# Will this change to a Trainium2 kernel pass its check?

The kernel runs 3 model parts in a row (siglip, confl, internlm) on the 8 cores of one Trainium2 chip. It is written with Tile and Bass and kept as a source tree under src/, which a build step joins into one file. The check builds it, runs it in the instruction-level simulator with the race detector on, and compares the outputs with a reference. The source before the change passes.

## The change

~~~diff
--- a/src/common/attention.py
+++ b/src/common/attention.py
@@ -52,7 +52,7 @@
 def out(nc, a, s, n, i, mix, bias, dh, rows):
     nc.vector.wait_ge(s.at_v, n + i + 1)
     nc.vector.tensor_scalar(mix(i % 2, i // 4), region(a, i, dh, rows), bias(i % 2), None, ALU.add).then_inc(s.at_x, 1)
-def run(nc, a, s, n, q, k, v, mix, bias, dh, rows, idle, ahead):
+def run(nc, a, s, n, q, k, v, mix, bias, dh, rows, idle, between):
     score(nc, a, s, n, 0, q, k)
     peak(nc, a, s, n, 0)
     power(nc, a, s, n, 0)
@@ -69,10 +69,10 @@
                 peak(nc, a, s, n, i + 2)
             turn(nc, a, s, n, i)
             keep(nc, a, s, n, i)
-        if i == COMBOS:
-            ahead()
         if i:
             weigh(nc, a, s, n, i - 1, v, dh, rows)
             if (i - 1) % 4 > 1:
                 out(nc, a, s, n, i - 1, mix, bias, dh, rows)
+        for step in between.get(i, ()):
+            step()
 
--- a/src/common/mlp.py
+++ b/src/common/mlp.py
@@ -18,12 +18,13 @@
         hooks.get(m, lambda: None)()
 def pieces(D):
     return [(u, lo, min(512, D - lo)) for u in range(2) for lo in range(0, D, 512)]
-def down(nc, a, s, h, n, D, lhs, sizes, w, ready, loaded, both, hooks, later=None):
+def steps(nc, a, s, h, n, D, lhs, sizes, w, ready, loaded, both, later=None):
     t, part, count = nc.tensor, a[f"part{h}"], len(pieces(D)) // 2
-    t.wait_ge(*loaded)
-    t.wait_ge(s.dn_act, n[1])
-    t.wait_ge(s.dn_dve, n[2])
-    for q, (u, lo, cols) in enumerate(pieces(D)):
+    def step(q, u, lo, cols):
+        if q == 0:
+            t.wait_ge(*loaded)
+            t.wait_ge(s.dn_act, n[1])
+            t.wait_ge(s.dn_dve, n[2])
         ps, dve = a.f32(2 + q % 2, cols), both and q % 2
         if q > 1:
             t.wait_ge(*((s.dn_dve, n[2] + q // 2) if dve else (s.dn_act, n[1] + (q // 2 if both else q - 1))))
@@ -36,12 +37,15 @@
         eng.wait_ge(s.dn_pe, n[0] + q + 1)
         out = part[:, u, lo : lo + cols]
         (eng.tensor_copy(out, ps) if dve else eng.copy(out, ps)).then_inc(s.dn_dve if dve else s.dn_act, 1)
+        if q % count == count - 1:
+            copies = n[1] + (q // 2 if both else q) + 1, n[2] + ((q + 1) // 2 if both else 0)
+            send = lambda: scatter(nc, a, s, h, u, D, copies)
+            send() if later is None else later.append(send)
+    return [lambda q=q, p=p: step(q, *p) for q, p in enumerate(pieces(D))]
+def down(todo, hooks):
+    for q, step in enumerate(todo):
+        step()
         hooks.get(q, lambda: None)()
-        if q % count == count - 1:
-            u and hooks.get("last", lambda: None)()
-            copies = n[1] + (q // 2 if both else q) + 1, n[2] + ((q + 1) // 2 if both else 0)
-            send = lambda u=u, copies=copies: scatter(nc, a, s, h, u, D, copies)
-            send() if later is None else later.append(send)
 def scatter(nc, a, s, h, u, D, copies):
     nc.gpsimd.wait_ge(s.dn_act, copies[0])
     nc.gpsimd.wait_ge(s.dn_dve, copies[1])
--- a/src/common/vectors.py
+++ b/src/common/vectors.py
@@ -42,8 +42,9 @@
         t.wait_ge(*load)
     for j in range(0, n, per):
         ps, k = a.f32(banks[j // per]), min(per, n - j)
-        if j // per > 1 or (j and banks[0] == banks[1]):
-            t.wait_ge(act[0], act[1] + j // per - (banks[0] != banks[1]))
+        before = [i for i in range(j // per) if banks[i] == banks[j // per]]
+        if before:
+            t.wait_ge(act[0], act[1] + before[-1] + 1)
         for i in range(k):
             x = t.matmul(ps[:, i * W : i * W + W], a["selg"][:, :], rows[:, j + i, :], start=True, stop=True, skip_group_check=True)
         x.then_inc(pe[0], 1)
--- a/src/confl/attn.py
+++ b/src/confl/attn.py
@@ -1,7 +1,7 @@
 from src.common import attention, mlp
-from src.confl import plan
+from src.confl import chain, plan
 from src.confl.config import D, DH
-def run(nc, a, s, stream, n, outs, pieces):
+def run(nc, a, s, stream, n, outs, pieces, k0):
     nc.tensor.wait_ge(s.rot_dve, 8)
     nc.tensor.wait_ge(s.rot_act, 4)
     rows = lambda hd: slice(64 * hd, 64 * hd + 64)
@@ -9,10 +9,12 @@
     k = lambda hd: a["kT"][:, 0, :]
     v = lambda c, hd: a["V"][:, c, hd * DH : hd * DH + DH]
     mix = lambda hd, h: a["mixT"][rows(hd), 0, h * 256 : h * 256 + 256]
-    out = lambda h: project(nc, a, s, stream, h, outs, tuple(x + h * y for x, y in zip(pieces, (4, 2, 2))))
-    attention.run(nc, a, s, n, q, k, v, mix, lambda hd: 0.0, DH, 64, 5, lambda: out(0))
-    out(1)
-def project(nc, a, s, stream, h, outs, pieces):
+    out = lambda h, both: project(nc, a, s, stream, h, outs, tuple(x + h * y for x, y in zip(pieces, (4, 2, 2))), both)
+    half0 = out(0, True)
+    attention.run(nc, a, s, n, q, k, v, mix, lambda hd: 0.0, DH, 64, 5, {5: half0[0:2], 6: half0[2:4]})
+    chain.collect(nc, a, s, 0, k0, 1.0)
+    mlp.down(out(1, False), {})
+def project(nc, a, s, stream, h, outs, pieces, both):
     lhs = lambda m, u: a["mixT"][:, 0, h * 256 + u * 128 : h * 256 + u * 128 + 128]
-    mlp.down(nc, a, s, h, pieces, D, lhs, [128], a["cw_o"], [(s.at_x, outs + 2 * h + 2)], stream.at(plan.WO), True, {})
+    return mlp.steps(nc, a, s, h, pieces, D, lhs, [128], a["cw_o"], [(s.at_x, outs + 2 * h + 2)], stream.at(plan.WO), both)
 
--- a/src/confl/conv.py
+++ b/src/confl/conv.py
@@ -62,5 +62,5 @@
             nc.scalar.activation(a["mixT"][:, 0, h * 256 : h * 256 + 256], a.b16(5 + h, 256), ACT.Silu, bias=vec("b_dw"), scale=vec("g_dw")).then_inc(s.cv_act, 1)
 def project(nc, a, s, stream, h, pieces, hooks):
     lhs = lambda m, u: a["mixT"][:, 0, h * 256 + u * 128 : h * 256 + u * 128 + 128]
-    mlp.down(nc, a, s, h, pieces, D, lhs, [128], a["cw_pw2"], [(s.cv_act, h + 1)], stream.at(plan.PW2), True, hooks)
+    mlp.down(mlp.steps(nc, a, s, h, pieces, D, lhs, [128], a["cw_pw2"], [(s.cv_act, h + 1)], stream.at(plan.PW2), True), hooks)
 
--- a/src/confl/ff.py
+++ b/src/confl/ff.py
@@ -8,5 +8,5 @@
 def down(nc, a, s, stream, h, f, n, pieces, load, hooks, later=None):
     lhs = lambda m, u: a[f"hid{h}"][:, m, u * 128 : u * 128 + 128]
     ready = [(s.up_act, n + m + 1) for m in range(len(FF))]
-    mlp.down(nc, a, s, h, pieces, D, lhs, FF, a[f"cw_{f}down"], ready, stream.at(load), False, hooks, later=later)
+    mlp.down(mlp.steps(nc, a, s, h, pieces, D, lhs, FF, a[f"cw_{f}down"], ready, stream.at(load), False, later), hooks)
 
--- a/src/confl/plan.py
+++ b/src/confl/plan.py
@@ -1,6 +1,7 @@
 from concourse import bass
 from src.confl.config import TAPS
-(F1UP, F1DOWN, WQ, WK, WV, WO, COS, SIN, B_F1, B_O, PW1U, PW1G, PW2, B_PW2, F2UP, F2DOWN, B_F2, NORMS) = range(15, 33)
+(F1UP, F1DOWN, WQ, WK, WV, WO, COS, SIN, B_F1, B_O, PW1U, PW1G, PW2, B_PW2, B_F2, NORMS) = range(15, 31)
+F2UP, F2DOWN = 51, 52
 ROW = {"b_f1down": (B_F1, 4), "b_o": (B_O, 5), "b_pw2": (B_PW2, 6), "b_f2down": (B_F2, 7)}
 NORM = ("f1", "a", "c", "f2", "out")
 def vectors(vec, row, ins, pid):
@@ -31,10 +32,11 @@
         put(PW1U + i, a["cw_pw1"][:, i, :, :], rows(g("w_pw1"), 8)[:, :, bass.ds(pid * 128 + 1024 * i, 128)])
     put(PW2, a["cw_pw2"][:, :, :], rows(g("w_pw2"), 1))
     row("b_pw2")
-    put(F2UP, a["cw_f2up"][:, :, :], rows(g("w_f2up"), 8))
-    put(F2DOWN, a["cw_f2down"][:, :, :], rows(g("w_f2down"), 4))
     row("b_f2down")
     for i, n in enumerate(NORM):
         for j in range(2):
             put(NORMS + 2 * i + j, a["rowL"][:, 2 * i + j, :], g(("g_", "b_")[j] + n).rearrange("(g w) -> g w", g=4))
+def load_last(nc, a, stream, ins):
+    stream.load(nc.sync, F2UP, a["cw_f2up"][:, :, :], rows(ins["confl_w_f2up"], 8))
+    stream.load(nc.sync, F2DOWN, a["cw_f2down"][:, :, :], rows(ins["confl_w_f2down"], 4))
 
--- a/src/internlm/plan.py
+++ b/src/internlm/plan.py
@@ -1,8 +1,8 @@
-FIRST = 42
-KEY = (*range(FIRST, FIRST + 6), FIRST + 7, FIRST + 15)
-VALS = (FIRST + 6, FIRST + 8, FIRST + 16, FIRST + 17)
-W = FIRST + 9
-WO = FIRST + 18
+FIRST = 40
+KEY = (*range(FIRST, FIRST + 6), FIRST + 7, FIRST + 8)
+VALS = (FIRST + 6, FIRST + 9, FIRST + 10, FIRST + 19)
+W = FIRST + 13
+WO = FIRST + 20
 KB, KQ, VB = 16, 8, 32
 def vectors(vec, row, ins):
     for t in range(2):
@@ -16,15 +16,12 @@
 def values(nc, a, stream, ins, c):
     src = ins["internlm_v_past"].rearrange("b k s e -> s (b k) e")
     stream.load(nc.sync, VALS[c], a[f"v{c}"][:, :, :], src[:, VB * c : VB * c + VB, :])
-def weights(nc, a, stream, ins):
-    lo, i = 0, W
-    for n in ("w_q", "w_k", "w_v"):
-        w = ins[f"internlm_{n}"]
+def weights(nc, a, stream, ins, which):
+    for i in which:
+        w, lo = ins[f"internlm_w_{'qkv'[i]}"], (0, 256, 384)[i]
         for t in range(2):
             out = a["iw_qkv"][:, 8 * t : 8 * t + 8, lo : lo + w.shape[1]]
-            stream.load(nc.sync, i, out, w[1024 * t : 1024 * t + 1024, :].rearrange("(p c) n -> p c n", c=8))
-            i += 1
-        lo += w.shape[1]
+            stream.load(nc.sync, W + 2 * i + t, out, w[1024 * t : 1024 * t + 1024, :].rearrange("(p c) n -> p c n", c=8))
 def last(nc, a, stream, ins):
     stream.load(nc.sync, WO, a["iw_o"][:, :, :], ins["internlm_w_o"].rearrange("(g p) n -> p g n", p=128))
 
--- a/src/prologue.py
+++ b/src/prologue.py
@@ -37,21 +37,23 @@
     wait(s.sct[1][1], 2)
     iplan.values(nc, a, stream, ins, 0)
     wait(s.sct[0][1], 3)
-    iplan.keys(nc, a, stream, ins, range(6, 7))
+    iplan.keys(nc, a, stream, ins, range(6, 8))
     wait(s.sct[1][1], 3)
     iplan.values(nc, a, stream, ins, 1)
     wait(s.gat[1], 3)
-    iplan.weights(nc, a, stream, ins)
-    iplan.keys(nc, a, stream, ins, range(7, 8))
+    iplan.values(nc, a, stream, ins, 2)
+    cplan.load_last(nc, a, stream, ins)
     wait(s.gat[1], 4)
-    iplan.values(nc, a, stream, ins, 2)
+    iplan.weights(nc, a, stream, ins, range(1))
+    wait(s.conv, 1)
+    iplan.weights(nc, a, stream, ins, range(1, 3))
     wait(s.sct[1][1], 6)
     iplan.values(nc, a, stream, ins, 3)
     iplan.last(nc, a, stream, ins)
 def columns(nc, a, s, vt, vc):
-    vectors.columns(nc, a, vt, a["rowT"], a.f32(4, vt.w), (s.vec_in3, 16 * len(vt.loads)), s.vec_pe)
-    vectors.keep(nc, a.f32(4, vt.w), a["taps"][:, :], (s.vec_pe, 3), s.vec_dve)
+    vectors.columns(nc, a, vt, a["rowT"], a.f32(0, vt.w), (s.vec_in3, 16 * len(vt.loads)), s.vec_pe)
+    vectors.keep(nc, a.f32(0, vt.w), a["taps"][:, :], (s.vec_pe, 3), s.vec_dve)
     vectors.keep(nc, a["colC"][:, 0 : vc.w], a["vecC"][:, 0 : vc.w], (s.vec_in2, 16 * len(vc.loads)), s.vec_dve)
-    for eng in (nc.scalar, nc.vector):
+    for eng in (nc.scalar, nc.vector, nc.tensor):
         eng.wait_ge(s.vec_dve, 3)
 
--- a/src/schedule.py
+++ b/src/schedule.py
@@ -31,17 +31,17 @@
     start.run(nc, a, s, stream, S("b_q"), finish)
     sattn.run(nc, a, s, stream)
     table(nc, a, ACT.Gelu_apprx_tanh, 0)
-    schain.collect(nc, a, s, 0)
     schain.settle(nc, a, s, 0)
     own.launch(nc, a, s, 0, 0, 288)
-    nc.tensor.wait_ge(s.at_x, 4)
+    prologue.columns(nc, a, s, vt, vc)
     tables.norms(nc, a, s, stream)
+    schain.collect(nc, a, s, 1)
+    schain.settle(nc, a, s, 1)
+    own.launch(nc, a, s, 1, 0, 288)
     nc.vector.wait_ge(s.tab_act, 11)
     nc.tensor.wait_ge(s.tab_act, 11)
-    prologue.columns(nc, a, s, vt, vc)
-    schain.collect(nc, a, s, 1)
     up_bias = a["vecS"][:, vs.col["b_up"] : vs.col["b_up"] + 4], S("b_up_t")
-    sff.up(nc, a, s, stream, 0, up_bias, {0: lambda: schain.settle(nc, a, s, 1), 1: lambda: own.launch(nc, a, s, 1, 0, 288)})
+    sff.up(nc, a, s, stream, 0, up_bias, {})
     tables.expand(nc, a, s, stream, a["taps"])
     cqkv.clear(nc, a, s)
     sff.down(nc, a, s, stream, 0, {})
@@ -50,32 +50,33 @@
     table(nc, a, ACT.Silu, 1)
     tables.turn(nc, a, s)
     up1 = lambda h, hooks: ff.up(nc, a, s, stream, h, "f1", 10 + 4 * h, 2, C("b_f1up"), cplan.F1UP, hooks)
-    down1 = lambda h, hooks: ff.down(nc, a, s, stream, h, "f1", 10 + 4 * h, (24 + 4 * h, 18 + 4 * h, 6), cplan.F1DOWN, hooks)
+    down1 = lambda h, hooks: ff.down(nc, a, s, stream, h, "f1", 10 + 4 * h, (24 + 4 * h, 21 + 4 * h, 3), cplan.F1DOWN, hooks)
     up1(0, {2: lambda: take(1), 3: lambda: go(1, 1, 0)})
     down1(0, {0: lambda: out(1, 1)})
     nc.tensor.wait_ge(s.tab_dve, 3)
     key(0)
     up1(1, {1: lambda: got(0, 2, 0.5), 2: lambda: go(0, 2, 1), 3: lambda: own.launch(nc, a, s, 0, 2, 256, False)})
     down1(1, {})
-    cqkv.project(nc, a, s, stream, 0, 3, (26, 6), C1, {1: lambda: got(1, 2, 0.5), 2: lambda: go(1, 2, 1)})
+    cqkv.project(nc, a, s, stream, 0, 3, (29, 3), C1, {1: lambda: got(1, 2, 0.5), 2: lambda: go(1, 2, 1)})
     out(1, 2)
     cqkv.rotate(nc, a, s, 0)
-    cqkv.project(nc, a, s, stream, 1, 3, (26, 6), C1)
+    cqkv.project(nc, a, s, stream, 1, 3, (29, 3), C1)
     table(nc, a, ACT.Exp, 2)
     cqkv.rotate(nc, a, s, 1)
     for h in range(2):
         outputs.send(nc, s, full[0], a[f"y0_{h}"][:, :], h, s.yout0)
-    attn.run(nc, a, s, stream, 8, 4, (32, 26, 6))
+    attn.run(nc, a, s, stream, 8, 4, (32, 29, 3), 3)
     table(nc, a, ACT.Sigmoid, 3)
-    for h in range(2):
-        got(h, 3, 1.0)
-        go(h, 3, 2)
-        out(h, 3)
+    go(0, 3, 2)
+    out(0, 3)
     key(1)
-    nc.tensor.wait_ge(s.dn_act, 30)
-    nc.tensor.wait_ge(s.dn_dve, 10)
+    got(1, 3, 1.0)
+    go(1, 3, 2)
+    out(1, 3)
+    key(2)
+    nc.tensor.wait_ge(s.dn_act, 35)
+    nc.tensor.wait_ge(s.dn_dve, 5)
     conv.glu(nc, a, s, stream, 0, 4, C1)
-    key(2)
     conv.glu(nc, a, s, stream, 1, 4, C1)
     table(nc, a, ACT.Silu, 4)
     nc.tensor.wait_ge(s.kt_act, 6)
@@ -86,7 +87,7 @@
     conv.norm(nc, a, s, C1)
     nc.tensor.wait_ge(s.kt_act, 10)
     for j, h in enumerate((1, 0)):
-        conv.project(nc, a, s, stream, h, (40 + 4 * j, 30 + 2 * j, 10 + 2 * j), {})
+        conv.project(nc, a, s, stream, h, (40 + 4 * j, 35 + 2 * j, 5 + 2 * j), {})
     nc.tensor.wait_ge(s.cv_dve, 4)
     for h in (1, 0):
         got(h, 4, 1.0)
@@ -94,7 +95,7 @@
         out(h, 4)
         key(6 - h)
     up2 = lambda j, h, hooks: ff.up(nc, a, s, stream, h, "f2", 18 + 4 * j, 5, C("b_f2up"), cplan.F2UP, hooks)
-    down2 = lambda j, h, hooks, later=None: ff.down(nc, a, s, stream, h, "f2", 18 + 4 * j, (48 + 4 * j, 34 + 4 * j, 14), cplan.F2DOWN, hooks, later)
+    down2 = lambda j, h, hooks, later=None: ff.down(nc, a, s, stream, h, "f2", 18 + 4 * j, (48 + 4 * j, 39 + 4 * j, 9), cplan.F2DOWN, hooks, later)
     for t in range(2):
         iqkv.fold(nc, a, s, stream, C(f"ilm_g{t}"), t)
     up2(0, 1, {})
--- a/src/siglip/attn.py
+++ b/src/siglip/attn.py
@@ -1,5 +1,5 @@
-from src.common import attention, exchange, mlp, own, vectors
-from src.siglip import plan
+from src.common import attention, exchange, mlp
+from src.siglip import chain, plan
 from src.siglip.config import D, DH
 def run(nc, a, s, stream):
     q = lambda hd, t: a["qT"][:, hd, t * 128 : t * 128 + 128]
@@ -10,21 +10,14 @@
     for sem in (s.qk_dve, s.qk_act, s.v_act, s.v_dve):
         nc.tensor.wait_ge(sem, 2)
     nc.gpsimd.wait_ge(s.v_pe, 4)
-    nc.gpsimd.wait_ge(s.res_pe, 2)
     exchange.credit(nc, s, s.free, *(a[n][:] for n in ("recv0", "recv1", "hall0", "hall1")))
     nc.gpsimd.wait_ge(s.free, exchange.ARRIVE)
-    nc.tensor.wait_ge(s.res_act, 2)
-    attention.run(nc, a, s, 0, q, k, v, mix, bias, DH, 0, 5, lambda: project(nc, a, s, stream, 0))
-    project(nc, a, s, stream, 1)
-    loaded = [stream.at(i) for i in (plan.BO, plan.BD, plan.GM, plan.BM)]
-    vectors.spread(nc, a, (4, 7, 4, 7), a["brow"][:, 0:4, :], a["normS"], loaded, (s.tab_pe, 0), (s.tab_act, 0))
-    nc.tensor.wait_ge(s.tab_act, 4)
-    nc.vector.wait_ge(s.res_act, 2)
-    nc.vector.wait_ge(s.tab_act, 4)
-    for h in range(2):
-        own.prepare(nc, a, h, a["normS"][:, 0, :])
-def project(nc, a, s, stream, h):
+    half0 = project(nc, a, s, stream, 0, True)
+    attention.run(nc, a, s, 0, q, k, v, mix, bias, DH, 0, 5, {5: half0[0:2], 6: half0[2:4], 7: half0[4:6]})
+    chain.collect(nc, a, s, 0)
+    mlp.down(project(nc, a, s, stream, 1, False), {})
+def project(nc, a, s, stream, h, both):
     lhs = lambda m, u: a["mixT"][:, m, h * 256 + u * 128 : h * 256 + u * 128 + 128]
     ready = [(s.at_x, 2 * h + 1), (s.at_x, 2 * h + 2)]
-    mlp.down(nc, a, s, h, (6 * h, 3 * h, 3 * h), D, lhs, [128, 128], a["sw_o"], ready, stream.at(plan.WO), True, {})
+    return mlp.steps(nc, a, s, h, (6 * h, 3 * h, 3 * h), D, lhs, [128, 128], a["sw_o"], ready, stream.at(plan.WO), both)
 
--- a/src/siglip/entry.py
+++ b/src/siglip/entry.py
@@ -1,5 +1,7 @@
 from concourse import bass, mybir
+from src.common import own, vectors
 from src.common.rsqrt import rsqrt
+from src.siglip import plan
 from src.siglip.config import EPS, K, W
 ALU = mybir.AluOpType
 CUT = 5
@@ -38,17 +40,25 @@
     nc.scalar.copy(out[:, 0:CUT, :], view(0, CUT)).then_inc(s.n1_act, 1)
     nc.vector.wait_ge(s.n1_pe, 2 * t + 2)
     nc.vector.tensor_copy(out[:, CUT:K, :], view(2, K - CUT)).then_inc(s.n1_evd, 1)
+def norms(nc, a, s, stream):
+    nc.tensor.wait_ge(s.n1_act, 4)
+    nc.tensor.wait_ge(s.n1_evd, 4)
+    loaded = [stream.at(i) for i in (plan.BO, plan.BD, plan.GM, plan.BM)]
+    vectors.spread(nc, a, range(4), a["brow"][:, 0:4, :], a["normS"], loaded, (s.tab_pe, 0), (s.tab_act, 0))
 def residual_load(nc, a, s, ins, pid):
     for t in range(4):
         nc.gpsimd.dma_start(out=a["x64"][16 * t : 16 * t + 16, :], in_=ins["siglip_x"][bass.ds(pid * 16 + 128 * t, 16), :]).then_inc(s.res_in, 16)
 def residual(nc, a, s):
     nc.tensor.wait_ge(s.res_in, 64)
-    nc.tensor.wait_ge(s.qk_act, 2)
+    nc.tensor.wait_ge(s.tab_act, 4)
     for h in range(2):
-        ps, r = a.f32(5 + h, W), slice(32 * h, 32 * h + 32)
+        ps, r = a.f32(h, W), slice(32 * h, 32 * h + 32)
         for g in range(4):
             i = nc.tensor.matmul(ps[32 * g : 32 * g + 32, :], a["ident"][r, r], a["x64"][r, W * g : W * g + W], start=True, stop=True, skip_group_check=True)
         i.then_inc(s.res_pe, 1)
         nc.scalar.wait_ge(s.res_pe, h + 1)
         nc.scalar.copy(a["xown"][:, h, 0:W], ps).then_inc(s.res_act, 1)
+    nc.vector.wait_ge(s.res_act, 2)
+    for h in range(2):
+        own.prepare(nc, a, h, a["normS"][:, 0, :])
 
--- a/src/siglip/ff.py
+++ b/src/siglip/ff.py
@@ -11,5 +11,5 @@
     lhs = lambda m, u: a[f"hid{h}"][0 : FF[m], m, u * 128 : u * 128 + 128]
     ready = [(s.up_act, 5 * h + m + 1) for m in range(5)]
     nc.tensor.wait_ge(*stream.at(plan.DOWN_T))
-    mlp.down(nc, a, s, h, (12 + 6 * h, 6 + 6 * h, 6), D, lhs, FF, a["sw_down"], ready, stream.at(plan.DOWN), False, hooks)
+    mlp.down(mlp.steps(nc, a, s, h, (12 + 6 * h, 9 + 6 * h, 3), D, lhs, FF, a["sw_down"], ready, stream.at(plan.DOWN), False), hooks)
 
--- a/src/siglip/qkv.py
+++ b/src/siglip/qkv.py
@@ -10,8 +10,9 @@
         x = nc.gpsimd.memset(a[n][64:128, :, :], 0.0)
     x.then_inc(s.zero, 1)
 def fold(nc, a, s, stream):
-    t, w, ps, bias = nc.tensor, a["sw_qkv"], a.f32(0, 6), a["biasA"]
+    t, w, ps, bias = nc.tensor, a["sw_qkv"], a.f32(2, 6), a["biasA"]
     t.wait_ge(s.col_act, 1)
+    t.wait_ge(s.n1_evd, 1)
     for i in range(3):
         t.wait_ge(*stream.at(plan.WQ + i))
         for hd in range(HEADS):
@@ -32,7 +33,7 @@
     x.then_inc(s.fold_k, 1)
 def biases(nc, a, s, rows):
     nc.vector.wait_ge(s.fold_pe, 1)
-    nc.vector.tensor_tensor(a["qkvb"][0:DH, :], a.f32(0, 6)[0:DH, :], rows[0:DH, 0:6], ALU.add).then_inc(s.fold_dve, 1)
+    nc.vector.tensor_tensor(a["qkvb"][0:DH, :], a.f32(2, 6)[0:DH, :], rows[0:DH, 0:6], ALU.add).then_inc(s.fold_dve, 1)
 def keys(nc, a, s, h):
     t, h1, w = nc.tensor, a["h1"], a["sg_qkv"]
     t.wait_ge(s.n1_act, 2 * h + 2)
@@ -62,6 +63,7 @@
     t, h1, w = nc.tensor, a["h1"], a["sg_qkv"]
     t.wait_ge(s.fold_w, 2)
     t.wait_ge(s.fold_dve, 1)
+    t.wait_ge(s.res_act, 2)
     for u in range(4):
         ps = a.f32(u, QKV)
         for c in range(K):
--- a/src/siglip/start.py
+++ b/src/siglip/start.py
@@ -3,6 +3,8 @@
     for pair in range(2):
         for j in range(2):
             entry.statistics(nc, a, 2 * pair + j, stream.at(plan.X0 + 2 * pair + j))
+        if pair:
+            qkv.biases(nc, a, s, rows)
         entry.normalize(nc, a, s, pair)
         if pair == 0:
             qkv.scale(nc, a, s, stream, 0)
@@ -12,12 +14,12 @@
         if pair == 0:
             qkv.scale_k(nc, a, s, stream)
             finish()
+            qkv.fold(nc, a, s, stream)
         else:
             qkv.scale(nc, a, s, stream, 2)
+            entry.norms(nc, a, s, stream)
         qkv.keys(nc, a, s, pair)
-    qkv.fold(nc, a, s, stream)
-    qkv.biases(nc, a, s, rows)
+    entry.residual(nc, a, s)
     qkv.keep(nc, a, s)
     qkv.values(nc, a, s)
-    entry.residual(nc, a, s)
 
~~~

## Review

The diff reorders src/schedule.py around prologue.columns, tables.norms and schain.collect, and moves siglip's spread to entry.norms. Which calls stand before and after each moved call in src/schedule.py?

~~~text
$ cat -n src/schedule.py | sed -n '1,80p'
1	from concourse import mybir
2	from src import prologue
3	from src.common import outputs, own, plan, vectors
4	from src.common.arena import Arena
5	from src.common.sems import Sems
6	from src.common.stream import Stream
7	from src.common.warm import table, warm
8	from src.confl import attn, chain, conv, ff, tables
9	from src.confl import plan as cplan
10	from src.confl import qkv as cqkv
11	from src.internlm import keys, mix, scores, spread
12	from src.internlm import qkv as iqkv
13	from src.siglip import attn as sattn
14	from src.siglip import chain as schain
15	from src.siglip import ff as sff
16	from src.siglip import start
17	ACT = mybir.ActivationFunctionType
18	BF = mybir.dt.bfloat16
19	def blocks(nc, a, s, stream, vs, vc, vt, full):
20	    S, C = (lambda n: a["vecS"][:, vs.col[n] :]), (lambda n: a["vecC"][:, vc.col[n] :])
21	    C1 = lambda n: C(n)[:, 0:1]
22	    key = lambda c: keys.chunk(nc, a, s, stream, c, (4, 7))
23	    got = lambda h, k, factor: chain.collect(nc, a, s, h, k, factor)
24	    take = lambda h: chain.handover(nc, a, s, h, 1, 288)
25	    go = lambda h, k, n: chain.settle(nc, a, s, h, k, n)
26	    out = lambda h, k: own.launch(nc, a, s, h, k, 256)
27	    def finish():
28	        vectors.keep(nc, a.f32(7, vs.w), a["vecS"][:, 0 : vs.w], (s.vec_pe, 2), s.vec_dve)
29	        for eng in (nc.scalar, nc.vector, nc.tensor):
30	            eng.wait_ge(s.vec_dve, 1)
31	    start.run(nc, a, s, stream, S("b_q"), finish)
32	    sattn.run(nc, a, s, stream)
33	    table(nc, a, ACT.Gelu_apprx_tanh, 0)
34	    schain.collect(nc, a, s, 0)
35	    schain.settle(nc, a, s, 0)
36	    own.launch(nc, a, s, 0, 0, 288)
37	    nc.tensor.wait_ge(s.at_x, 4)
38	    tables.norms(nc, a, s, stream)
39	    nc.vector.wait_ge(s.tab_act, 11)
40	    nc.tensor.wait_ge(s.tab_act, 11)
41	    prologue.columns(nc, a, s, vt, vc)
42	    schain.collect(nc, a, s, 1)
43	    up_bias = a["vecS"][:, vs.col["b_up"] : vs.col["b_up"] + 4], S("b_up_t")
44	    sff.up(nc, a, s, stream, 0, up_bias, {0: lambda: schain.settle(nc, a, s, 1), 1: lambda: own.launch(nc, a, s, 1, 0, 288)})
45	    tables.expand(nc, a, s, stream, a["taps"])
46	    cqkv.clear(nc, a, s)
47	    sff.down(nc, a, s, stream, 0, {})
48	    sff.up(nc, a, s, stream, 1, up_bias, {3: lambda: take(0), 4: lambda: go(0, 1, 0)})
49	    sff.down(nc, a, s, stream, 1, {1: lambda: out(0, 1)})
50	    table(nc, a, ACT.Silu, 1)
51	    tables.turn(nc, a, s)
52	    up1 = lambda h, hooks: ff.up(nc, a, s, stream, h, "f1", 10 + 4 * h, 2, C("b_f1up"), cplan.F1UP, hooks)
53	    down1 = lambda h, hooks: ff.down(nc, a, s, stream, h, "f1", 10 + 4 * h, (24 + 4 * h, 18 + 4 * h, 6), cplan.F1DOWN, hooks)
54	    up1(0, {2: lambda: take(1), 3: lambda: go(1, 1, 0)})
55	    down1(0, {0: lambda: out(1, 1)})
56	    nc.tensor.wait_ge(s.tab_dve, 3)
57	    key(0)
58	    up1(1, {1: lambda: got(0, 2, 0.5), 2: lambda: go(0, 2, 1), 3: lambda: own.launch(nc, a, s, 0, 2, 256, False)})
59	    down1(1, {})
60	    cqkv.project(nc, a, s, stream, 0, 3, (26, 6), C1, {1: lambda: got(1, 2, 0.5), 2: lambda: go(1, 2, 1)})
61	    out(1, 2)
62	    cqkv.rotate(nc, a, s, 0)
63	    cqkv.project(nc, a, s, stream, 1, 3, (26, 6), C1)
64	    table(nc, a, ACT.Exp, 2)
65	    cqkv.rotate(nc, a, s, 1)
66	    for h in range(2):
67	        outputs.send(nc, s, full[0], a[f"y0_{h}"][:, :], h, s.yout0)
68	    attn.run(nc, a, s, stream, 8, 4, (32, 26, 6))
69	    table(nc, a, ACT.Sigmoid, 3)
70	    for h in range(2):
71	        got(h, 3, 1.0)
72	        go(h, 3, 2)
73	        out(h, 3)
74	    key(1)
75	    nc.tensor.wait_ge(s.dn_act, 30)
76	    nc.tensor.wait_ge(s.dn_dve, 10)
77	    conv.glu(nc, a, s, stream, 0, 4, C1)
78	    key(2)
79	    conv.glu(nc, a, s, stream, 1, 4, C1)
80	    table(nc, a, ACT.Silu, 4)
~~~

Line 41 shows prologue.columns used to follow tables.norms and the tab_act 11 wait; the change puts it ahead of both. The diff also rewrites the bank wait inside src/common/vectors.py. What do spread, columns and keep read, write, wait on and increment there?

~~~text
$ cat -n src/common/vectors.py | sed -n '1,65p'
1	class Vectors:
2	    def __init__(self):
3	        self.n, self.w, self.col, self.loads, self.cuts = 0, 0, {}, [], []
4	    def add(self, name, ap, k=1, blocks=1, starts=(0,)):
5	        n = ap.shape[0]
6	        self.col[name] = self.w
7	        self.loads.append((self.n, n, ap))
8	        for b in range(blocks):
9	            m = n // blocks
10	            for c in range(k):
11	                self.cuts += [(self.w, self.n + b * m + c, m // k, k, p) for p in starts]
12	                self.w += 1
13	        self.n += n
14	class Columns:
15	    def __init__(self):
16	        self.w, self.col, self.loads = 0, {}, []
17	    def add(self, name, ap, k=1):
18	        self.col[name] = self.w
19	        self.loads.append((self.w, k, ap))
20	        self.w += k
21	def load_columns(eng, vec, tile, sem):
22	    for lo, k, ap in vec.loads:
23	        eng.dma_start(out=tile[:, lo : lo + k], in_=ap.rearrange("(p k) -> p k", k=k)).then_inc(sem, 16)
24	def load(eng, vec, row, sem):
25	    for lo, n, ap in vec.loads:
26	        eng.dma_start(out=row[:, lo : lo + n], in_=ap.rearrange("(r n) -> r n", r=1)).then_inc(sem, 16)
27	def columns(nc, a, vec, row, ps, loaded, sem, part=slice(None)):
28	    t, one = nc.tensor, a["ident"][0:1, 0:1]
29	    if not part.start:
30	        t.matmul(ps, a["ident"][:, :], a["sel"][:, 0, 16:17].broadcast_to([128, vec.w]), start=True, stop=True, skip_group_check=True)
31	    t.wait_ge(*loaded)
32	    for w, lo, n, k, p in vec.cuts[part]:
33	        x = t.matmul(ps[p : p + n, w : w + 1], row[:, lo : lo + (n - 1) * k + 1 : k], one, start=True, stop=True, skip_group_check=True)
34	    x.then_inc(sem, 1)
35	def keep(nc, ps, out, ready, sem):
36	    nc.vector.wait_ge(*ready)
37	    nc.vector.tensor_copy(out, ps).then_inc(sem, 1)
38	def spread(nc, a, banks, rows, out, loaded, pe, act):
39	    t, n, W = nc.tensor, rows.shape[1], rows.shape[2]
40	    per = 512 // W
41	    for load in loaded:
42	        t.wait_ge(*load)
43	    for j in range(0, n, per):
44	        ps, k = a.f32(banks[j // per]), min(per, n - j)
45	        if j // per > 1 or (j and banks[0] == banks[1]):
46	            t.wait_ge(act[0], act[1] + j // per - (banks[0] != banks[1]))
47	        for i in range(k):
48	            x = t.matmul(ps[:, i * W : i * W + W], a["selg"][:, :], rows[:, j + i, :], start=True, stop=True, skip_group_check=True)
49	        x.then_inc(pe[0], 1)
50	        nc.scalar.wait_ge(pe[0], pe[1] + j // per + 1)
51	        nc.scalar.copy(out[:, j : j + k, :], ps[:, 0 : k * W].rearrange("p (i w) -> p i w", i=k)).then_inc(act[0], 1)
~~~

The diff gives spread range(4) in src/siglip/entry.py and rewrites its bank wait, and moves column scratch from bank 4 to 0. Which banks, counts and semaphores do the calls of spread and the lines with f32, tab_act, tab_pe or res_act use across src/?

~~~text
$ grep -rnE 'spread\(|tab_act|tab_pe|res_act|res_pe|normS|a\.f32\(|a\.b16\(' src
src/prologue.py:21:    ps, loaded = a.f32(7, vs.w), (s.vec_in, 16 * len(vs.loads))
src/prologue.py:52:    vectors.columns(nc, a, vt, a["rowT"], a.f32(4, vt.w), (s.vec_in3, 16 * len(vt.loads)), s.vec_pe)
src/prologue.py:53:    vectors.keep(nc, a.f32(4, vt.w), a["taps"][:, :], (s.vec_pe, 3), s.vec_dve)
src/schedule.py:28:        vectors.keep(nc, a.f32(7, vs.w), a["vecS"][:, 0 : vs.w], (s.vec_pe, 2), s.vec_dve)
src/schedule.py:39:    nc.vector.wait_ge(s.tab_act, 11)
src/schedule.py:40:    nc.tensor.wait_ge(s.tab_act, 11)
src/schedule.py:107:    def last_spread():
src/internlm/mix.py:6:    t, ps = nc.tensor, a.f32(7, 256)
src/internlm/mix.py:26:            x = t.matmul(a.f32(bank), a["mixI"][:, g * 128 : g * 128 + 128], a["iw_o"][:, g, cols], start=g == 0, stop=g == 1)
src/internlm/mix.py:30:        (eng.tensor_copy if n % 2 else eng.copy)(part[:, cols], a.f32(bank)).then_inc(sem, 1)
src/internlm/mix.py:39:    t, ps, recv = nc.tensor, a.f32(6, 256), flat(a["recv1"])
src/internlm/spread.py:17:    nc.tensor.matmul(a.f32(BANK, 1), a["gsum"][:, :], a["mv"][:, 1, 0:1], start=True, stop=True).then_inc(s.il_pe, 1)
src/internlm/spread.py:21:    v.tensor_scalar(tot[:, 1:2], a.f32(BANK, 1), -1.0 / 256, -EPS, ALU.mult, ALU.add)
src/internlm/scores.py:8:    t, ps = nc.tensor, a.f32(2, 256)
src/internlm/scores.py:22:    t.transpose(a.b16(6, B), a["vT"][:, :], a["ident"][:, :]).then_inc(s.il_pe, 1)
src/internlm/scores.py:24:    nc.scalar.copy(a["vN"][:, :], a.b16(6, B)).then_inc(s.il_act, 1)
src/internlm/scores.py:27:        x = t.transpose(a.f32(3, 256)[:, g * 128 : g * 128 + 128], a["sT"][:, g * 128 : g * 128 + 128], a["ident32"][:, :])
src/internlm/scores.py:33:    v, sc = a.f32(3, 256).rearrange("p (g s) -> p g s", g=2), nc.scalar
src/internlm/scores.py:58:    pt = a.b16(4, 256)
src/internlm/qkv.py:32:    nc.scalar.copy(a["vT"][:, :], a.f32(7, B)).then_inc(s.il_act, 1)
src/internlm/qkv.py:46:    turn(nc, a, by_group(a.f32(0, 2 * B)), by_group(a["it1"][:, :]), q).then_inc(s.il_dve, 1)
src/internlm/qkv.py:48:    turn(nc, a, a.f32(1, B), a["it2"][:, 0:B], a["rot"][:, :])
src/internlm/keys.py:8:        ps, n = a.b16(banks[i]), 2 * c + i
src/internlm/keys.py:17:        src = a.b16(banks[i]).rearrange("p (r b q) -> p b q r", r=GROUP, b=plan.KB)
src/common/warm.py:4:        nc.tensor.matmul(a.f32(bank), a["ident"][:, :], zeros, start=True, stop=True, skip_group_check=True)
src/common/mlp.py:10:        ps = a.f32((n + m) % 2, 256)
src/common/mlp.py:27:        ps, dve = a.f32(2 + q % 2, cols), both and q % 2
src/common/plan.py:44:    yield chain(86272, 94464, ("normS", BF, 128, 4, 288), ("normL", BF, 128, 8, 256))
src/common/vectors.py:38:def spread(nc, a, banks, rows, out, loaded, pe, act):
src/common/vectors.py:44:        ps, k = a.f32(banks[j // per]), min(per, n - j)
src/common/own.py:8:    t, ps, recv, sel = nc.tensor, a.f32(BANK + h, W), a[f"recv{h}"], a["sel"]
src/common/own.py:22:    v.scalar_tensor_tensor(x, a.f32(BANK + h, W), factor, x, ALU.mult, ALU.add)
src/common/own.py:34:    nc.tensor.matmul(a.f32(BANK + h, 2), a["gsum"][:, :], a["mv"][:, h, :], start=True, stop=True).then_inc(s.own_pe[h], 1)
src/common/own.py:36:    v, ps, tot = nc.vector, a.f32(BANK + h, 2), a["tot"][:, h, :]
src/common/attention.py:11:    nc.tensor.matmul(a.f32(i % 2), q(i % 2, i // 2), k(i % 2), start=True, stop=True).then_inc(s.at_s, 1)
src/common/attention.py:14:    nc.vector.tensor_reduce(a["sm"][:, i % 4, 0:1], a.f32(i % 2), AX.X, ALU.max, negate=True).then_inc(s.at_m, 1)
src/common/attention.py:20:    nc.scalar.activation(a["P"][:, i % 3, :], a.f32(i % 2), ACT.Exp, bias=sm[:, 0:1], accum_out=sm[:, 1:2]).then_inc(s.at_e, 1)
src/common/attention.py:30:    t, P, ps = nc.tensor, a["P"][:, i % 3, :], a.f32(5 + i % 2)
src/common/attention.py:41:    nc.scalar.copy(a["PT"][:, i % 2, :], a.f32(5 + i % 2)).then_inc(s.at_c, 1)
src/common/sems.py:4:v_act v_dve res_pe res_act vec_in cst_dve vec_pe vec_dve rot_pe rot_dve
(85 lines in all)
~~~

The spread of lines 38-51 copies on Activation; W 288 makes one row per bank, so range(4) is banks 0 to 3. Line 44 of src/common/plan.py puts normS and normL in one byte range, and normS is now written before the attention. Which tiles share bytes with normS, taps, brow, x64, xown and the reordered weights?

~~~text
$ cat -n src/common/plan.py | sed -n '1,80p'
1	from concourse import mybir
2	BF, F = mybir.dt.bfloat16, mybir.dt.float32
3	SLAB = 208896
4	def chain(o, end, *items):
5	    out = {}
6	    for name, dtype, *shape in items:
7	        n = 4 if dtype == F else 2
8	        for s in shape[1:]:
9	            n *= s
10	        out[name] = (o, shape, dtype)
11	        o += -(-n // 32) * 32
12	    assert o <= end, (items[0][0], o, end)
13	    return out
14	def constants():
15	    yield chain(0, 2176, ("ident", BF, 128, 128), ("sel", BF, 128, 2, 32), ("gsum", F, 128, 128), ("selg", BF, 4, 128),
16	                ("perm", BF, 128, 128), ("fold", F, 128, 32), ("ident32", F, 128, 128), ("junk", F, 128, 8), ("ones", F, 128, 1))
17	    yield chain(2176, 11072, ("biasA", BF, 128, 9), ("gainA", F, 128, 9), ("colC", BF, 128, 96), ("vecS", F, 128, 64),
18	                ("vecC", F, 128, 96), ("taps", F, 128, 17), ("brow", BF, 4, 8, 288), ("qkvb", F, 128, 6), ("biasL", BF, 128, 4, 256))
19	def owner():
20	    both = lambda name, dtype, n: ((name + "0", dtype, 128, n), (name + "1", dtype, 128, n))
21	    yield chain(11072, 22528, ("xown", F, 128, 2, 288), *both("xn", BF, 288), *both("tmp", F, 288), ("normO", BF, 128, 2, 256),
22	                *both("hsend", BF, 288), ("st", F, 128, 2, 6), ("mv", F, 128, 2, 2), ("tot", F, 128, 2, 4), ("nw", F, 128, 2, 2, 4),
23	                *both("y0_", BF, 288), *both("y1_", BF, 256), ("y2", BF, 128, 256))
24	def exchange():
25	    both = lambda name, *shape: ((name + "0", BF, *shape), (name + "1", BF, *shape))
26	    yield chain(22528, 55296, *both("hall", 128, 8, 288), *both("part", 128, 2, 1152), *both("recv", 128, 2, 1152), *both("hid", 128, 5, 256))
27	    yield chain(22528, 50176, ("h1", BF, 128, 9, 512), ("xnat", BF, 128, 4, 1152), ("xn1_0", BF, 128, 1152), ("xn1_1", BF, 128, 1152),
28	                ("st1", F, 128, 4, 3, 6), ("mv1", F, 128, 4, 2), ("nx1", F, 128, 2, 2), ("nw1", F, 128, 2, 2, 2), ("x64", BF, 64, 1152))
29	    yield chain(50176, 55296, ("y2all", BF, 128, 8, 256))
30	def scratch():
31	    yield chain(55296, 67776, ("qT", BF, 128, 2, 512), ("kT", BF, 128, 2, 512), ("V", BF, 128, 4, 144), ("P", BF, 128, 3, 512),
32	                ("PT", BF, 128, 2, 512), ("mixT", BF, 128, 2, 512), ("sm", F, 128, 4, 4))
33	    yield chain(55296, 67776, ("rowS", BF, 1, 5632))
34	    yield chain(67776, 86272, ("cs", BF, 128, 2, 4, 32), ("cexp", BF, 128, 8, 128), ("cosT", BF, 128, 512), ("sinT", BF, 128, 512),
35	                ("swap", BF, 128, 128), ("diag", BF, 128, 15, 128), ("uT", BF, 128, 526), ("qraw", BF, 128, 512), ("kraw", BF, 128, 512),
36	                ("vraw", BF, 128, 2, 256), ("rt", F, 128, 2, 256), ("sig", F, 128, 2, 256), ("cst", F, 128, 4, 6), ("cmv", F, 128, 4, 2),
37	                ("csq", F, 128, 2, 4), ("ctot", F, 128, 2, 4), ("cstall", F, 128, 8, 8), ("cn", BF, 128, 4, 128))
38	    yield chain(68288, 70336, ("inverse", BF, 128, 3, 128))
39	    yield chain(77536, 86272, ("rowL", BF, 4, 10, 256))
40	    yield chain(67776, 86272, ("it1", F, 128, 256), ("it2", F, 128, 128), ("rot", F, 128, 128), ("prod", F, 128, 256), ("vT", BF, 128, 128),
41	                ("vN", BF, 128, 128), ("qI", BF, 128, 128, 2), ("sT", F, 128, 256), ("im", F, 128, 4), ("isum", F, 128, 8),
42	                ("iP", F, 128, 2, 128), ("iPb", BF, 128, 2, 128), ("idiag", BF, 128, 2, 128), ("iPT", BF, 128, 128, 2), ("mixI", BF, 128, 256))
43	def weights():
44	    yield chain(86272, 94464, ("normS", BF, 128, 4, 288), ("normL", BF, 128, 8, 256))
45	    yield chain(94880, 128480, ("sw_qkv", BF, 128, 3, 9, 144), ("sw_o", BF, 128, 2, 1152), ("sw_up", BF, 128, 9, 538), ("sw_down", BF, 128, 5, 1152))
46	    yield chain(94464, 102656, ("v0", BF, 128, 32, 128))
47	    yield chain(102656, 110848, ("v1", BF, 128, 32, 128))
48	    yield chain(112096, 128480, ("v2", BF, 128, 32, 128), ("v3", BF, 128, 32, 128))
49	    yield chain(128480, 175584, ("cw_f1up", BF, 128, 8, 512), ("cw_f1down", BF, 128, 4, 1024), ("cw_qkv", BF, 128, 3, 8, 128), ("cw_o", BF, 128, 1, 1024),
50	                ("cw_pw1", BF, 128, 2, 8, 128), ("cw_pw2", BF, 128, 1, 1024), ("cw_f2up", BF, 128, 8, 512), ("cw_f2down", BF, 128, 4, 1024))
51	    yield chain(128480, 144864, ("iw_qkv", BF, 128, 16, 512))
52	    yield chain(144864, 153056, ("iw_o", BF, 128, 2, 2048))
53	    yield chain(175584, SLAB, ("kTc", BF, 128, 128, 128))
54	    yield chain(191968, 208352, ("rowT", BF, 1, 2048), ("sg_qkv", BF, 128, 3, 9, 144))
55	def tables():
56	    for part in (constants, owner, exchange, scratch, weights):
57	        yield from part()
~~~

The bank list shows mlp on banks 0 to 3 and attention on 0, 1, 5 and 6. Fold now uses bank 2, spread uses banks 0 to 3 and residual banks 0 and 1. Which banks do the other siglip projections in src/siglip/qkv.py use, and what waits stand on each?

~~~text
$ cat -n src/siglip/qkv.py | sed -n '1,80p'
1	from concourse import mybir
2	from src.siglip import plan
3	from src.siglip.config import DH, HEADS, K, QKV, SCALE
4	ALU = mybir.AluOpType
5	ACT = mybir.ActivationFunctionType
6	BANKS = (4, 7, 5, 6)
7	def clear(nc, a, s):
8	    nc.gpsimd.wait_ge(s.vec_pe, 2)
9	    for n in ("sw_o", "qT", "kT", "mixT"):
10	        x = nc.gpsimd.memset(a[n][64:128, :, :], 0.0)
11	    x.then_inc(s.zero, 1)
12	def fold(nc, a, s, stream):
13	    t, w, ps, bias = nc.tensor, a["sw_qkv"], a.f32(0, 6), a["biasA"]
14	    t.wait_ge(s.col_act, 1)
15	    for i in range(3):
16	        t.wait_ge(*stream.at(plan.WQ + i))
17	        for hd in range(HEADS):
18	            out = ps[0:DH, 2 * i + hd : 2 * i + hd + 1]
19	            for c in range(K):
20	                x = t.matmul(out, w[:, i, c, hd * DH : hd * DH + DH], bias[:, c : c + 1], start=c == 0, stop=c == K - 1, skip_group_check=True)
21	    x.then_inc(s.fold_pe, 1)
22	def scale(nc, a, s, stream, i):
23	    nc.vector.wait_ge(s.col_act, 1)
24	    nc.vector.wait_ge(*stream.at(plan.WQ + i))
25	    gain = a["gainA"][:, :].unsqueeze(2).broadcast_to([128, K, QKV])
26	    nc.vector.tensor_tensor(a["sg_qkv"][:, i, :, :], a["sw_qkv"][:, i, :, :], gain, ALU.mult).then_inc(s.fold_w, 1)
27	def scale_k(nc, a, s, stream):
28	    nc.scalar.wait_ge(s.col_act, 1)
29	    nc.scalar.wait_ge(*stream.at(plan.WK))
30	    for c in range(K):
31	        x = nc.scalar.activation(a["sg_qkv"][:, 1, c, :], a["sw_qkv"][:, 1, c, :], ACT.Copy, scale=a["gainA"][:, c : c + 1])
32	    x.then_inc(s.fold_k, 1)
33	def biases(nc, a, s, rows):
34	    nc.vector.wait_ge(s.fold_pe, 1)
35	    nc.vector.tensor_tensor(a["qkvb"][0:DH, :], a.f32(0, 6)[0:DH, :], rows[0:DH, 0:6], ALU.add).then_inc(s.fold_dve, 1)
36	def keys(nc, a, s, h):
37	    t, h1, w = nc.tensor, a["h1"], a["sg_qkv"]
38	    t.wait_ge(s.n1_act, 2 * h + 2)
39	    t.wait_ge(s.n1_evd, 2 * h + 2)
40	    for g in range(4):
41	        i, hd = g // 2, g % 2
42	        t.wait_ge(*((s.fold_w, 1), (s.fold_k, 1))[i])
43	        ps = a.f32(BANKS[g])[0:DH, h * 256 : h * 256 + 256]
44	        for c in range(K):
45	            x = t.matmul(ps, w[:, i, c, hd * DH : hd * DH + DH], h1[:, c, h * 256 : h * 256 + 256], start=c == 0, stop=c == K - 1, skip_group_check=True)
46	        x.then_inc(s.qk_pe, 1)
47	def keep(nc, a, s):
48	    nc.vector.wait_ge(s.fold_dve, 1)
49	    for eng in (nc.vector, nc.scalar, nc.tensor):
50	        eng.wait_ge(s.zero, 1)
51	    for g in range(4):
52	        i, hd = g // 2, g % 2
53	        ps, b = a.f32(BANKS[g])[0:DH, :], a["qkvb"][0:DH, g : g + 1]
54	        if i:
55	            nc.scalar.wait_ge(s.fold_dve, 1)
56	            nc.scalar.wait_ge(s.qk_pe, 5 + g)
57	            nc.scalar.activation(a["kT"][0:DH, hd, :], ps, ACT.Identity, bias=b).then_inc(s.qk_act, 1)
58	        else:
59	            nc.vector.wait_ge(s.qk_pe, 5 + g)
60	            nc.vector.tensor_scalar(a["qT"][0:DH, hd, :], ps, b, SCALE, ALU.add, ALU.mult).then_inc(s.qk_dve, 1)
61	def values(nc, a, s):
62	    t, h1, w = nc.tensor, a["h1"], a["sg_qkv"]
63	    t.wait_ge(s.fold_w, 2)
64	    t.wait_ge(s.fold_dve, 1)
65	    for u in range(4):
66	        ps = a.f32(u, QKV)
67	        for c in range(K):
68	            x = t.matmul(ps, h1[:, c, u * 128 : u * 128 + 128], w[:, 2, c, :], start=c == 0, stop=c == K - 1)
69	        x.then_inc(s.v_pe, 1)
70	        eng, sem = ((nc.scalar, s.v_act), (nc.vector, s.v_dve))[u % 2]
71	        eng.wait_ge(s.v_pe, u + 1)
72	        (eng.tensor_copy if u % 2 else eng.copy)(a["V"][:, u, 0:QKV], ps).then_inc(sem, 1)
~~~

The reads showed x64 beside h1, not on it (28), rowT and sg_qkv under kTc (53-54), fold moved to bank 2, keys on 4, 7, 5, 6 and values on 0 to 3. The hunk in src/siglip/entry.py adds norms and moves residual to banks 0 and 1. Which banks do the transposes of each pair write, and does a wait order them after biases has read bank 2?

~~~text
$ cat -n src/siglip/entry.py | sed -n '1,56p'
1	from concourse import bass, mybir
2	from src.common.rsqrt import rsqrt
3	from src.siglip.config import EPS, K, W
4	ALU = mybir.AluOpType
5	CUT = 5
6	def statistics(nc, a, t, loaded):
7	    v, x, st = nc.vector, a["xnat"][:, t, :], a["st1"][:, t, :, :]
8	    v.wait_ge(*loaded)
9	    for i in range(3):
10	        v.bn_stats(st[:, i, :], x[:, i * 384 : i * 384 + 384])
11	    v.drain()
12	    v.bn_aggr(a["mv1"][:, t, :], st)
13	def normalize(nc, a, s, pair):
14	    v, mv, nx = nc.vector, a["mv1"], a["nx1"][:, pair, :]
15	    v.drain()
16	    v.tensor_scalar(nx, mv[:, 2 * pair : 2 * pair + 2, 1], -1.0, -EPS, ALU.mult, ALU.add)
17	    r = rsqrt(v, nx, a["nw1"][:, pair, :, :])
18	    v.drain()
19	    for j in range(2):
20	        t = 2 * pair + j
21	        if pair:
22	            v.wait_ge(s.n1_pe, 2 * j + 2)
23	        v.tensor_scalar(a[f"xn1_{j}"][:, :], a["xnat"][:, t, :], mv[:, t, 0:1], r[:, j : j + 1], ALU.subtract, ALU.mult).then_inc(s.n1_dve, 1)
24	def turn(nc, a, s, t):
25	    p, xn = nc.tensor, a[f"xn1_{t % 2}"][:, :].rearrange("r (p c) -> r c p", c=K)
26	    p.wait_ge(s.n1_dve, t + 1)
27	    for first, last, b, sem in ((0, CUT, 0, s.n1_act), (CUT, K, 2, s.n1_evd)):
28	        if t > 1:
29	            p.wait_ge(sem, t - 1)
30	        for c in range(first, last):
31	            o = (c - first) * 128
32	            i = p.transpose(a.b16(b + t % 2)[:, o : o + 128], xn[:, c, :], a["ident"][:, :])
33	        i.then_inc(s.n1_pe, 1)
34	def keep(nc, a, s, t):
35	    out = a["h1"][:, :, t * 128 : t * 128 + 128]
36	    view = lambda b, n: a.b16(b + t % 2)[:, 0 : n * 128].rearrange("p (c t) -> p c t", c=n)
37	    nc.scalar.wait_ge(s.n1_pe, 2 * t + 1)
38	    nc.scalar.copy(out[:, 0:CUT, :], view(0, CUT)).then_inc(s.n1_act, 1)
39	    nc.vector.wait_ge(s.n1_pe, 2 * t + 2)
40	    nc.vector.tensor_copy(out[:, CUT:K, :], view(2, K - CUT)).then_inc(s.n1_evd, 1)
41	def residual_load(nc, a, s, ins, pid):
42	    for t in range(4):
43	        nc.gpsimd.dma_start(out=a["x64"][16 * t : 16 * t + 16, :], in_=ins["siglip_x"][bass.ds(pid * 16 + 128 * t, 16), :]).then_inc(s.res_in, 16)
44	def residual(nc, a, s):
45	    nc.tensor.wait_ge(s.res_in, 64)
46	    nc.tensor.wait_ge(s.qk_act, 2)
47	    for h in range(2):
48	        ps, r = a.f32(5 + h, W), slice(32 * h, 32 * h + 32)
49	        for g in range(4):
50	            i = nc.tensor.matmul(ps[32 * g : 32 * g + 32, :], a["ident"][r, r], a["x64"][r, W * g : W * g + W], start=True, stop=True, skip_group_check=True)
51	        i.then_inc(s.res_pe, 1)
52	        nc.scalar.wait_ge(s.res_pe, h + 1)
53	        nc.scalar.copy(a["xown"][:, h, 0:W], ps).then_inc(s.res_act, 1)
~~~

Transposes of even t write banks 0 and 2, odd t banks 1 and 3 (27-33); turn waits n1_dve, which normalize sets after biases, so bank 2 is ordered. Spread now reads selg and brow earlier, and loads are reordered in src/prologue.py. What does that file load or build, on which queue, and behind which waits?

~~~text
$ cat -n src/prologue.py | sed -n '1,60p'
1	from src.common import consts, vectors
2	from src.common.exchange import ARRIVE
3	from src.confl import plan as cplan
4	from src.internlm import plan as iplan
5	from src.siglip import entry, qkv
6	from src.siglip import plan as splan
7	def first(nc, a, s, stream, ins, vs, vc, vt):
8	    splan.vectors(vs, ins)
9	    vectors.load(nc.scalar, vs, a["rowS"], s.vec_in)
10	    splan.load(nc, a, stream, ins)
11	    consts.make(nc, a, s)
12	    nc.sync.wait_ge(*stream.at(splan.WV))
13	    splan.load_rest(nc, a, s, stream, ins)
14	    pid = nc.sync.partition_id()
15	    cplan.load(nc, a, stream, ins, pid)
16	    cplan.vectors(vc, vt, ins, pid)
17	    iplan.vectors(vc, vt, ins)
18	    vectors.load(nc.sync, vt, a["rowT"], s.vec_in3)
19	    vectors.load_columns(nc.sync, vc, a["colC"], s.vec_in2)
20	    nc.tensor.wait_ge(s.con_dve, 1)
21	    ps, loaded = a.f32(7, vs.w), (s.vec_in, 16 * len(vs.loads))
22	    vectors.columns(nc, a, vs, a["rowS"], ps, loaded, s.vec_pe, slice(0, 18))
23	    nc.scalar.wait_ge(s.vec_pe, 1)
24	    nc.scalar.copy(a["biasA"][:, :], ps[:, 0:9])
25	    nc.scalar.copy(a["gainA"][:, :], ps[:, 9:18]).then_inc(s.col_act, 1)
26	    qkv.clear(nc, a, s)
27	    entry.residual_load(nc, a, s, ins, nc.gpsimd.partition_id())
28	    nc.tensor.wait_ge(s.col_act, 1)
29	    vectors.columns(nc, a, vs, a["rowS"], ps, loaded, s.vec_pe, slice(18, None))
30	def later(nc, a, s, stream, ins):
31	    wait = lambda sem, n: nc.sync.wait_ge(sem, ARRIVE * n)
32	    wait(s.gat[0], 1)
33	    iplan.keys(nc, a, stream, ins, range(3))
34	    wait(s.sct[0][1], 2)
35	    nc.sync.wait_ge(s.vec_pe, 3)
36	    iplan.keys(nc, a, stream, ins, range(3, 6))
37	    wait(s.sct[1][1], 2)
38	    iplan.values(nc, a, stream, ins, 0)
39	    wait(s.sct[0][1], 3)
40	    iplan.keys(nc, a, stream, ins, range(6, 7))
41	    wait(s.sct[1][1], 3)
42	    iplan.values(nc, a, stream, ins, 1)
43	    wait(s.gat[1], 3)
44	    iplan.weights(nc, a, stream, ins)
45	    iplan.keys(nc, a, stream, ins, range(7, 8))
46	    wait(s.gat[1], 4)
47	    iplan.values(nc, a, stream, ins, 2)
48	    wait(s.sct[1][1], 6)
49	    iplan.values(nc, a, stream, ins, 3)
50	    iplan.last(nc, a, stream, ins)
51	def columns(nc, a, s, vt, vc):
52	    vectors.columns(nc, a, vt, a["rowT"], a.f32(4, vt.w), (s.vec_in3, 16 * len(vt.loads)), s.vec_pe)
53	    vectors.keep(nc, a.f32(4, vt.w), a["taps"][:, :], (s.vec_pe, 3), s.vec_dve)
54	    vectors.keep(nc, a["colC"][:, 0 : vc.w], a["vecC"][:, 0 : vc.w], (s.vec_in2, 16 * len(vc.loads)), s.vec_dve)
55	    for eng in (nc.scalar, nc.vector):
56	        eng.wait_ge(s.vec_dve, 3)
~~~

The prologue puts every load on nc.sync or nc.scalar except residual_load; PE waits con_dve 1 at line 20, and spread reads selg with no wait of its own (41-48). Spread now runs before the attention, so: where is selg built, behind which semaphore, and which banks do the spread callers and BANK constants name?

~~~text
$ grep -rnE '"selg"|spread\(|BANKS? =|con_dve|cst_dve|PSUM|"last"|region\(|dn_(act|dve), [0-9]|brow"|\.conv\b' src
src/prologue.py:20:    nc.tensor.wait_ge(s.con_dve, 1)
src/schedule.py:75:    nc.tensor.wait_ge(s.dn_act, 30)
src/schedule.py:76:    nc.tensor.wait_ge(s.dn_dve, 10)
src/schedule.py:107:    def last_spread():
src/internlm/mix.py:34:    sem, rounds = ((s.sct[1][0], 7), (s.sct[1][1], 7), (s.conv, 2), (s.free, 2))[n]
src/internlm/spread.py:7:BANK = 6
src/common/arena.py:5:BANKS = 8
src/common/mlp.py:38:        (eng.tensor_copy(out, ps) if dve else eng.copy(out, ps)).then_inc(s.dn_dve if dve else s.dn_act, 1)
src/common/mlp.py:41:            u and hooks.get("last", lambda: None)()
src/common/consts.py:6:    ident, sel, gsum, selg, perm, fold = (a[n] for n in ("ident", "sel", "gsum", "selg", "perm", "fold"))
src/common/consts.py:25:    v.tensor_copy(sel[:, 1, 16:32], fold[:, 0:16]).then_inc(s.con_dve, 1)
src/common/plan.py:15:    yield chain(0, 2176, ("ident", BF, 128, 128), ("sel", BF, 128, 2, 32), ("gsum", F, 128, 128), ("selg", BF, 4, 128),
src/common/plan.py:18:                ("vecC", F, 128, 96), ("taps", F, 128, 17), ("brow", BF, 4, 8, 288), ("qkvb", F, 128, 6), ("biasL", BF, 128, 4, 256))
src/common/vectors.py:38:def spread(nc, a, banks, rows, out, loaded, pe, act):
src/common/vectors.py:48:            x = t.matmul(ps[:, i * W : i * W + W], a["selg"][:, :], rows[:, j + i, :], start=True, stop=True, skip_group_check=True)
src/common/own.py:6:BANK = 5
src/common/attention.py:42:def region(a, i, dh, rows):
src/common/attention.py:48:    po = region(a, i, dh, rows)[:, c0 : c0 + 128]
src/common/attention.py:54:    nc.vector.tensor_scalar(mix(i % 2, i // 4), region(a, i, dh, rows), bias(i % 2), None, ALU.add).then_inc(s.at_x, 1)
src/common/sems.py:2:at_c at_v at_x con_pool con_dve col_act fin fin1 fin2 fin3 res_in
src/common/sems.py:4:v_act v_dve res_pe res_act vec_in cst_dve vec_pe vec_dve rot_pe rot_dve
src/common/sems.py:9:REMOTE = ["gat0", "gat1", "sct00", "sct01", "sct10", "sct11", "conv", "yout0", "yout1", "yout2", "last", "free"]
src/confl/tables.py:35:    vectors.spread(nc, a, (4, 7, 4, 7), a["rowL"][:, 0:8, :], a["normL"], loaded, (s.tab_pe, 4), (s.tab_act, 4))
src/confl/tables.py:37:    vectors.spread(nc, a, (4,), a["rowL"][:, 8:10, :], a["normO"], (), (s.tab_pe, 8), (s.tab_act, 8))
src/confl/tables.py:38:    vectors.spread(nc, a, (7, 7), a["brow"][:, 4:8, 0:256], a["biasL"], (), (s.tab_pe, 9), (s.tab_act, 9))
src/confl/plan.py:20:    row = lambda n: put(ROW[n][0], a["brow"][:, ROW[n][1], 0:256], g(n).rearrange("(g w) -> g w", g=4))
src/confl/conv.py:40:    v.tensor_tensor(mv[:, :, 1], mv[:, :, 1], sq, ALU.add).then_inc(s.cst_dve, 1)
src/confl/conv.py:41:    nc.gpsimd.wait_ge(s.cst_dve, 1)
src/confl/conv.py:42:    exchange.gather(nc, s, a["cstall"][:, :, :], mv[:, :, :].rearrange("p t z -> p (t z)"), s.conv)
src/confl/conv.py:45:    v.wait_ge(s.conv, ARRIVE)
src/siglip/attn.py:20:    vectors.spread(nc, a, (4, 7, 4, 7), a["brow"][:, 0:4, :], a["normS"], loaded, (s.tab_pe, 0), (s.tab_act, 0))
src/siglip/plan.py:29:        put(i, a["brow"][:, i - BO, :], g(n).rearrange("(g w) -> g w", g=4))
src/siglip/qkv.py:6:BANKS = (4, 7, 5, 6)
~~~

Spread's callers outside siglip are src/confl/tables.py 35-38, and own uses BANK 5 (own.py:6); those lines did not show selg's build, left open against con_dve. The diff puts projection steps on banks 2 and 3 inside attention and own's collect of half 0, on bank 5, right after. Which banks do scores, transposes, region and idle use, and which waits release them?

~~~text
$ cat -n src/common/attention.py | sed -n '1,80p'
1	from concourse import mybir
2	from src.common.warm import warm
3	ALU = mybir.AluOpType
4	ACT = mybir.ActivationFunctionType
5	AX = mybir.AxisListType
6	COMBOS = 8
7	PV = ((2, 3), (4, 7))
8	def score(nc, a, s, n, i, q, k):
9	    if n + i > 1:
10	        nc.tensor.wait_ge(s.at_e, n + i - 1)
11	    nc.tensor.matmul(a.f32(i % 2), q(i % 2, i // 2), k(i % 2), start=True, stop=True).then_inc(s.at_s, 1)
12	def peak(nc, a, s, n, i):
13	    nc.vector.wait_ge(s.at_s, n + i + 1)
14	    nc.vector.tensor_reduce(a["sm"][:, i % 4, 0:1], a.f32(i % 2), AX.X, ALU.max, negate=True).then_inc(s.at_m, 1)
15	def power(nc, a, s, n, i):
16	    sm = a["sm"][:, i % 4, :]
17	    nc.scalar.wait_ge(s.at_m, n + i + 1)
18	    if n + i > 2:
19	        nc.scalar.wait_ge(s.at_t, n + i - 2)
20	    nc.scalar.activation(a["P"][:, i % 3, :], a.f32(i % 2), ACT.Exp, bias=sm[:, 0:1], accum_out=sm[:, 1:2]).then_inc(s.at_e, 1)
21	def scale(nc, a, s, n, i):
22	    v, sm = nc.vector, a["sm"][:, i % 4, :]
23	    v.wait_ge(s.at_e, n + i + 1)
24	    v.reciprocal(sm[:, 2:3], sm[:, 1:2])
25	    v.drain()
26	    if n + i > 2:
27	        v.wait_ge(s.at_t, n + i - 2)
28	    v.tensor_scalar(a["inverse"][:, i % 3, :], a["ident"][:, :], sm[:, 2:3], None, ALU.mult).then_inc(s.at_p, 1)
29	def turn(nc, a, s, n, i):
30	    t, P, ps = nc.tensor, a["P"][:, i % 3, :], a.f32(5 + i % 2)
31	    t.wait_ge(s.at_p, n + i + 1)
32	    if n + i > 1:
33	        t.wait_ge(s.at_c, n + i - 1)
34	    for c in range(4):
35	        x = t.matmul(ps[:, c * 128 : c * 128 + 128], P[:, c * 128 : c * 128 + 128], a["inverse"][:, i % 3, :], start=True, stop=True, skip_group_check=True)
36	    x.then_inc(s.at_t, 1)
37	def keep(nc, a, s, n, i):
38	    nc.scalar.wait_ge(s.at_t, n + i + 1)
39	    if n + i > 1:
40	        nc.scalar.wait_ge(s.at_v, n + i - 1)
41	    nc.scalar.copy(a["PT"][:, i % 2, :], a.f32(5 + i % 2)).then_inc(s.at_c, 1)
42	def region(a, i, dh, rows):
43	    lo = rows * (i % 2)
44	    return a.bank[PV[i // 4][i % 2]][lo : lo + dh, 0:256]
45	def weigh(nc, a, s, n, i, v, dh, rows):
46	    nc.tensor.wait_ge(s.at_c, n + i + 1)
47	    c0 = (i // 2 % 2) * 128
48	    po = region(a, i, dh, rows)[:, c0 : c0 + 128]
49	    for c in range(4):
50	        x = nc.tensor.matmul(po, v(c, i % 2), a["PT"][:, i % 2, c * 128 : c * 128 + 128], start=c == 0, stop=c == 3, skip_group_check=True)
51	    x.then_inc(s.at_v, 1)
52	def out(nc, a, s, n, i, mix, bias, dh, rows):
53	    nc.vector.wait_ge(s.at_v, n + i + 1)
54	    nc.vector.tensor_scalar(mix(i % 2, i // 4), region(a, i, dh, rows), bias(i % 2), None, ALU.add).then_inc(s.at_x, 1)
55	def run(nc, a, s, n, q, k, v, mix, bias, dh, rows, idle, ahead):
56	    score(nc, a, s, n, 0, q, k)
57	    peak(nc, a, s, n, 0)
58	    power(nc, a, s, n, 0)
59	    score(nc, a, s, n, 1, q, k)
60	    peak(nc, a, s, n, 1)
61	    warm(nc, a, idle, PV[0][0])
62	    for i in range(COMBOS + 1):
63	        if i < COMBOS:
64	            if i + 1 < COMBOS:
65	                power(nc, a, s, n, i + 1)
66	            scale(nc, a, s, n, i)
67	            if i + 2 < COMBOS:
68	                score(nc, a, s, n, i + 2, q, k)
69	                peak(nc, a, s, n, i + 2)
70	            turn(nc, a, s, n, i)
71	            keep(nc, a, s, n, i)
72	        if i == COMBOS:
73	            ahead()
74	        if i:
75	            weigh(nc, a, s, n, i - 1, v, dh, rows)
76	            if (i - 1) % 4 > 1:
77	                out(nc, a, s, n, i - 1, mix, bias, dh, rows)
~~~

PV (7) puts region's first half in banks 2 and 3, the second in 4 and 7; out i=3 precedes step 5, whose PE start waits at_x, and in siglip weigh of i=7 waits at_c 8, clearing banks 5 and 6. Load indices are renumbered in two plans, src/confl/plan.py and src/internlm/plan.py, so how does Stream, which schedule.py:6 imports, map an index to a semaphore and guard reuse?

~~~text
$ cat -n src/common/stream.py | sed -n '1,40p'
1	RING = 16
2	class Stream:
3	    def __init__(self, tc):
4	        self.ring = [tc.alloc_semaphore(f"load{i}") for i in range(RING)]
5	    def at(self, i):
6	        return self.ring[i % RING], 16 * (i // RING + 1)
7	    def load(self, eng, i, out, in_):
8	        if i >= RING:
9	            eng.wait_ge(self.ring[i % RING], 16 * (i // RING))
10	        eng.dma_start(out=out, in_=in_).then_inc(self.ring[i % RING], 16)
~~~

RING is 16 and load i waits for load i-16 on its queue (8-9), so the renumbering of issue order 40 to 60 keeps each slot in order. Open: selg's build against con_dve (consts.py:25), the ready waits of mlp, key(2) now close behind key(1), and dn counts. Which lines set and wait for these?

~~~text
$ grep -rnE 'selg|kt_act|kt_pe|in ready|ready\[|con_pool|xown|a\.bank\[|s\.dn_|def (prepare|collect|steps|glu)' src
src/schedule.py:75:    nc.tensor.wait_ge(s.dn_act, 30)
src/schedule.py:76:    nc.tensor.wait_ge(s.dn_dve, 10)
src/schedule.py:81:    nc.tensor.wait_ge(s.kt_act, 6)
src/schedule.py:87:    nc.tensor.wait_ge(s.kt_act, 10)
src/internlm/mix.py:38:def collect(nc, a, s):
src/internlm/scores.py:31:    return a.bank[1][:, 256:258]
src/internlm/qkv.py:24:    t.wait_ge(s.kt_act, 16)
src/internlm/qkv.py:29:            x = t.matmul(a.bank[bank][:, lo : lo + B], w, tokens.tile(a["hall1"], c, 1), start=c == 0, stop=c == K - 1)
src/internlm/keys.py:10:            t.wait_ge(s.kt_act, n - 1)
src/internlm/keys.py:14:        x.then_inc(s.kt_pe, 1)
src/internlm/keys.py:15:    nc.scalar.wait_ge(s.kt_pe, 2 * c + 2)
src/internlm/keys.py:18:        nc.scalar.copy(turned[:, :, :, GROUP * i : GROUP * i + GROUP], src).then_inc(s.kt_act, 1)
src/common/mlp.py:24:    t.wait_ge(s.dn_act, n[1])
src/common/mlp.py:25:    t.wait_ge(s.dn_dve, n[2])
src/common/mlp.py:29:            t.wait_ge(*((s.dn_dve, n[2] + q // 2) if dve else (s.dn_act, n[1] + (q // 2 if both else q - 1))))
src/common/mlp.py:32:                t.wait_ge(*ready[m] if q == 0 else ready[-1])
src/common/mlp.py:34:        i.then_inc(s.dn_pe, 1)
src/common/mlp.py:36:        eng.wait_ge(s.dn_pe, n[0] + q + 1)
src/common/mlp.py:38:        (eng.tensor_copy(out, ps) if dve else eng.copy(out, ps)).then_inc(s.dn_dve if dve else s.dn_act, 1)
src/common/mlp.py:46:    nc.gpsimd.wait_ge(s.dn_act, copies[0])
src/common/mlp.py:47:    nc.gpsimd.wait_ge(s.dn_dve, copies[1])
src/common/consts.py:6:    ident, sel, gsum, selg, perm, fold = (a[n] for n in ("ident", "sel", "gsum", "selg", "perm", "fold"))
src/common/consts.py:9:    p.affine_select(ident[:, :], ident[:, :], [[-1, 128]], ALU.is_equal, 0.0, base=0, channel_multiplier=1).then_inc(s.con_pool, 1)
src/common/consts.py:12:    v.wait_ge(s.con_pool, 1)
src/common/consts.py:16:    v.tensor_copy(selg[:, :].rearrange("p (g t) -> p g t", g=4), ident[0:4, 0:4].unsqueeze(2).broadcast_to([4, 4, 32]))
src/common/plan.py:15:    yield chain(0, 2176, ("ident", BF, 128, 128), ("sel", BF, 128, 2, 32), ("gsum", F, 128, 128), ("selg", BF, 4, 128),
src/common/plan.py:21:    yield chain(11072, 22528, ("xown", F, 128, 2, 288), *both("xn", BF, 288), *both("tmp", F, 288), ("normO", BF, 128, 2, 256),
src/common/vectors.py:48:            x = t.matmul(ps[:, i * W : i * W + W], a["selg"][:, :], rows[:, j + i, :], start=True, stop=True, skip_group_check=True)
src/common/own.py:15:def prepare(nc, a, h, bias, factor=1.0):
src/common/own.py:16:    x = a["xown"][:, h, 0 : bias.shape[1]]
src/common/own.py:19:    v, x = nc.vector, a["xown"][:, h, 0:W]
src/common/own.py:27:    v.bn_stats(st, a["xown"][:, h, 0:W])
src/common/own.py:45:    v.scalar_tensor_tensor(tmp, a["xown"][:, h, 0:W], mean, gain, ALU.subtract, ALU.mult)
src/common/attention.py:44:    return a.bank[PV[i // 4][i % 2]][lo : lo + dh, 0:256]
src/common/sems.py:2:at_c at_v at_x con_pool con_dve col_act fin fin1 fin2 fin3 res_in
src/common/sems.py:6:cv_act sent kt_pe kt_act il_pe il_dve il_act il_sq fold_dve il_fold
src/confl/chain.py:4:def collect(nc, a, s, h, k, factor):
src/confl/chain.py:8:    v, t, x, y, ps = nc.vector, nc.tensor, a["xown"][:, h, :], a[f"y0_{h}"], a.f32(own.BANK + h, Ws)
src/confl/chain.py:28:    v, x, tmp, (gain, bias) = nc.vector, a["xown"][:, h, 0:W], a[f"tmp{h}"][:, 0:W], norm(a, 4)
src/confl/conv.py:12:def glu(nc, a, s, stream, h, arrived, vec):
(44 lines in all)
~~~

The grep closed three: selg is written at consts.py:16 before con_dve at 25, mlp.py:32 waits ready in q 0, keys.py:10 waits kt_act n-1; dn waits were printed too. Left: key(2) now precedes glu(0), after key(1) as before. Which banks do glu's matmuls in src/confl/conv.py (line 12 on) write, and what waits release them?

~~~text
$ cat -n src/confl/conv.py | sed -n '10,62p'
10	GLU = ((0, 1), (2, 3))
11	CV = (4, 7, 0, 1)
12	def glu(nc, a, s, stream, h, arrived, vec):
13	    t, hall, w = nc.tensor, a[f"hall{h}"], a["cw_pw1"]
14	    t.wait_ge(s.gat[h], ARRIVE * arrived)
15	    for i in (1, 0):
16	        t.wait_ge(*stream.at(plan.PW1U + i))
17	        for c in range(K):
18	            x = t.matmul(a.f32(GLU[h][i], 256), w[:, i, c, :], tokens.half(hall, c), start=c == 0, stop=c == K - 1)
19	        x.then_inc(s.glu_pe, 1)
20	    nc.scalar.wait_ge(s.glu_pe, 2 * h + 1)
21	    nc.scalar.activation(a["sig"][:, h, :], a.f32(GLU[h][1], 256), ACT.Sigmoid, bias=vec("b_gate")).then_inc(s.glu_act, 1)
22	    nc.vector.wait_ge(s.glu_act, h + 1)
23	    nc.vector.wait_ge(s.glu_pe, 2 * h + 2)
24	    nc.vector.scalar_tensor_tensor(a["uT"][:, 7 + 256 * h : 263 + 256 * h], a.f32(GLU[h][0], 256), vec("b_u"), a["sig"][:, h, :], ALU.add, ALU.mult).then_inc(s.glu_dve, 1)
25	def taps(nc, a, s):
26	    p, v = nc.tensor, nc.vector
27	    for t in range(4):
28	        p.wait_ge(s.glu_dve, 2 if t else 1)
29	        for j in range(TAPS):
30	            x = p.matmul(a.f32(CV[t], 128), a["uT"][:, t * 128 + j : t * 128 + j + 128], a["diag"][:, j, :], start=j == 0, stop=j == TAPS - 1)
31	        x.then_inc(s.cv_pe, 1)
32	        v.wait_ge(s.cv_pe, t + 1)
33	        v.bn_stats(a["cst"][:, t, :], a.f32(CV[t], 128))
34	        v.drain()
35	        v.bn_aggr(a["cmv"][:, t, :], a["cst"][:, t, :])
36	    mv, sq = a["cmv"], a["csq"][:, 0, :]
37	    v.drain()
38	    v.tensor_tensor(sq, mv[:, :, 0], mv[:, :, 0], ALU.mult)
39	    v.drain()
40	    v.tensor_tensor(mv[:, :, 1], mv[:, :, 1], sq, ALU.add).then_inc(s.cst_dve, 1)
41	    nc.gpsimd.wait_ge(s.cst_dve, 1)
42	    exchange.gather(nc, s, a["cstall"][:, :, :], mv[:, :, :].rearrange("p t z -> p (t z)"), s.conv)
43	def norm(nc, a, s, vec):
44	    v, tot, sq = nc.vector, a["ctot"], a["csq"][:, 0, :]
45	    v.wait_ge(s.conv, ARRIVE)
46	    v.tensor_reduce(tot[:, :, :], a["cstall"][:, :, :].rearrange("p r (t z) -> p z t r", z=2), AX.X, ALU.add)
47	    v.drain()
48	    v.tensor_scalar(tot[:, :, :], tot[:, :, :], 0.125, None, ALU.mult)
49	    v.drain()
50	    v.tensor_tensor(sq, tot[:, 0, :], tot[:, 0, :], ALU.mult)
51	    v.drain()
52	    v.scalar_tensor_tensor(tot[:, 1, :], sq, EPS, tot[:, 1, :], ALU.subtract, ALU.subtract)
53	    rs = rsqrt(v, tot[:, 1, :], a["csq"])
54	    v.drain()
55	    for t in range(4):
56	        h = t // 2
57	        v.tensor_scalar(a["cn"][:, t, :], a.f32(CV[t], 128), tot[:, 0, t : t + 1], rs[:, t : t + 1], ALU.subtract, ALU.mult).then_inc(s.cv_dve, 1)
58	        nc.tensor.wait_ge(s.cv_dve, t + 1)
59	        nc.tensor.transpose(a.b16(5 + h, 256)[:, (t % 2) * 128 : (t % 2) * 128 + 128], a["cn"][:, t, :], a["ident"][:, :]).then_inc(s.cv_tr, 1)
60	        if t % 2:
61	            nc.scalar.wait_ge(s.cv_tr, t + 1)
62	            nc.scalar.activation(a["mixT"][:, 0, h * 256 : h * 256 + 256], a.b16(5 + h, 256), ACT.Silu, bias=vec("b_dw"), scale=vec("g_dw")).then_inc(s.cv_act, 1)
~~~

The last result showed glu on banks 0 to 3 (conv.py:10, 18), so key(2) on banks 4 and 7 before it opens no clash, and norm waits s.conv for ARRIVE as the new weights load does. Unread and still open: start.py 9-11, the rest of tables.py, own and siglip chain bodies. Does the check agree with a pass?

## Verdict

1. The change moves normS's spread and own.prepare before siglip's attention, puts residual ahead of keep and values in siglip's start, moves half 0's projection steps from attention's last pass to earlier ones (5 to 7 in siglip, 5 and 6 in confl), and reorders columns, keys and loads.
2. Bank 2: fold waits n1_evd 1. biases reads the bank before normalize sets the n1_dve that turn awaits (entry.py:23-26). norms waits n1_act 4 and n1_evd 4, residual waits tab_act 4, values waits res_act 2 and fold_dve.
3. spread, vectors.py:38-51: range(4) needs no reuse wait; for (4,7,4,7) and (7,7) the new formula gives the old counts. selg precedes con_dve (consts.py:16, 25; prologue.py:20).
4. Credits: x64 is now guarded by v_pe 4, since values first waits res_act 2.
5. Banks 2 and 3 in attention: region leaves them after out i=3, and mlp.py:32 waits at_x. Banks 4 and 7 are freed by half 1's ready waits, so the dropped at_x 4 wait is covered. Bank 5 is free after at_c 8. Bank 0 after columns is guarded by PE's vec_dve 3.
6. Counts: siglip 9/3, 15/3, 21/3; conformer 29/3, 35/5, 39/9, matching glu's 35 and 5.
7. Loads: order 40 to 60 keeps RING's guard. f2up and f2down share no bytes; v2 and iw_qkv wait for gat[1] 3 and 4.
8. key(2): keys.py:10 waits kt_act; glu uses 0 to 3.
9. Open but likely harmless: start.py 9-11, tables.py and own bodies. The greatest risk, bank 2, comes out ordered.

Forecast: passes.

## The check

~~~text
tile_stack_siglip_confl_internlm.py: 41 modules, 1446 lines
Relative error of output 0 in the simulator: 3.649e-03
Relative error of output 1 in the simulator: 4.975e-03
Relative error of output 2 in the simulator: 6.490e-03
1 passed
~~~

## What the pass rests on

The check passed with three outputs compared, so the ordering of banks 0 and 1 between spread, residual and values held. PE's wait for tab_act 4 in residual looks decisive, but keys of pair 1 stand between spread and residual on PE. Does the race detector judge by ordering edges or by simulated overlap in time?

~~~text
$ grep -rnE '[Rr]ace' docs
(library or docs, not printed)
~~~

The forecast needs the queue between spread and residual as the changed kernel has it. Which calls stand in src/siglip/start.py now, between norms, keys and residual, and where do turn and keep stand?

~~~text
$ grep -rnE 'entry\.|qkv\.|for |if |else' src/siglip/start.py
3:    for pair in range(2):
4:        for j in range(2):
5:            entry.statistics(nc, a, 2 * pair + j, stream.at(plan.X0 + 2 * pair + j))
6:        if pair:
7:            qkv.biases(nc, a, s, rows)
8:        entry.normalize(nc, a, s, pair)
9:        if pair == 0:
10:            qkv.scale(nc, a, s, stream, 0)
11:        for j in range(2):
12:            entry.turn(nc, a, s, 2 * pair + j)
13:            entry.keep(nc, a, s, 2 * pair + j)
14:        if pair == 0:
15:            qkv.scale_k(nc, a, s, stream)
17:            qkv.fold(nc, a, s, stream)
18:        else:
19:            qkv.scale(nc, a, s, stream, 2)
20:            entry.norms(nc, a, s, stream)
21:        qkv.keys(nc, a, s, pair)
22:    entry.residual(nc, a, s)
23:    qkv.keep(nc, a, s)
24:    qkv.values(nc, a, s)
~~~

start.py shows norms at 20, then keys at 21, then residual at 22, with turn and keep at 12-13 ahead of norms. What does the library state about how a RaceCondition is found?

~~~text
$ grep -rnE 'RaceCondition|race_detect|vector.?clock|happens.before|[Rr]ace detector' lib/concourse
(library or docs, not printed)
~~~

The lines from lib/concourse were not printed, so they did not show whether the race detector judges by ordering edges or by time. start.py 20-22 puts keys between norms and residual, and keys' printed waits name no spread copy. Does the run without residual's tab_act wait name banks 0 and 1 as racing?

In src/siglip/entry.py residual holds PE until tab_act reaches 4, so Activation has copied banks 0 to 3 of spread into normS. The change put both users on banks 0 and 1. Between them PE runs only keys(1), whose waits are on n1_act, n1_evd, fold_w and fold_k, and residual's res_in wait concerns the load. Without tab_act 4, nothing read orders Activation's copy of normS rows 0 and 1 before PE's residual matmuls overwrite banks 0 and 1, so the race detector should report a data race there.

~~~diff
--- a/src/siglip/entry.py
+++ b/src/siglip/entry.py
@@ -50,7 +50,6 @@
         nc.gpsimd.dma_start(out=a["x64"][16 * t : 16 * t + 16, :], in_=ins["siglip_x"][bass.ds(pid * 16 + 128 * t, 16), :]).then_inc(s.res_in, 16)
 def residual(nc, a, s):
     nc.tensor.wait_ge(s.res_in, 64)
-    nc.tensor.wait_ge(s.tab_act, 4)
     for h in range(2):
         ps, r = a.f32(h, W), slice(32 * h, 32 * h + 32)
         for g in range(4):
~~~

Data race: the simulator should stop with RaceCondition between PE's residual matmul writing PSUM bank 0, or bank 1, and Activation's spread copy reading that bank in src/common/vectors.py line 52 or nearby.

~~~text
tile_stack_siglip_confl_internlm.py: 41 modules, 1445 lines
E   concourse.bass_interp.WorkerRaceCondition: Worker process crashed during simulation: 1 (exit code 1), 2 (exit code 1), 3 (exit code 1), 4 (exit code 1), 5 (exit code 1), 6 (exit code 1), 7 (exit code 1), 8 (exit code 1)
E   Worker 1 raised bass_rust.PsumBankConflict: PSUM bank conflict (core 0): PE WRITE(bank0) and the earlier Activation READ(bank0) both use PSUM bank 0, partitions 0-31, and nothing orders them: the earlier instruction is Activation instruction #23 and engine PE is only synchronized with Activation instructions through #22. Two engines may not access one 2048-byte PSUM bank within the same 32-partition quadrant at the same time, reads included and whether or not their bytes overlap (here partitions 0-127 on Activation and 0-31 on PE): the bank is one single-ported RAM per partition and the hardware does not arbitrate. On trn2 the NEFF runs to completion and NRT reports TRAINIUM_NC_ERROR_TYPE_PSUM_COLLISION (NRT_EXEC_COMPLETED_WITH_ERR, code 1004), a colliding read can return corrupted data and a colliding Activation or DVE write is mostly dropped; measured for every pairing of a PE write, an Activation read or write and a DVE read or write in one block, clean across quadrants and across banks. Order the two with a semaphore wait, or put them on different banks. (neuron-cc's schedule
E   Prior Instruction I-679 : ACT TensorCopy wait:S[tab_pe]>=1 out=[dt.bfloat16@timed_kernel/normS_190_set:[[1152, 128], [1, 288]]] in=[dt.float32@bank0_set:[[512, 128], [1, 288]]]  update:S[tab_act]++1 layer=timed_kernel
E   Current Instruction I-732 :  PE Matmult wait:S[res_in]>=64 out=[dt.float32@bank0_set:[[512, 32], [1, 288]]] in=[dt.bfloat16@timed_kernel/x64_145_set:[[1152, 32], [1, 288]], dt.bfloat16@timed_kernel/ident_94_set:[[128, 32], [1, 32]]] start_tensor_calc=True stop_tensor_calc=True tile_size=(32, 32) tile_position=(0, 0)  layer=timed_kernel
E   Prior READ AP: PhysicalAccessPattern(ap=[[512, 128], [1, 288]], offset=0, dtype=dt.float32, dynamic_ap_info=None, memref='bank0', memsetref='bank0_set', shape_register=None, bass_ap=None)
E   Current WRITE AP: PhysicalAccessPattern(ap=[[512, 32], [1, 288]], offset=0, dtype=dt.float32, dynamic_ap_info=None, memref='bank0', memsetref='bank0_set', shape_register=None, bass_ap=None)
E   Prior Instruction Traceback:
E     File "test_sim_stack_siglip_confl_internlm.py", line 1161, in test_tile_stack_siglip_confl_internlm
E       _rtest()
E     File "test_sim_stack_siglip_confl_internlm.py", line 867, in test_tile_stack_siglip_confl_internlm
E       _ret = tile_stack_siglip_confl_internlm_kernel(tc, ins, outs)
E     File "src/main.py:6, in tile_stack_siglip_confl_internlm_kernel
E       schedule__run(tc, ins, outs)
E     File "src/schedule.py:149, in schedule__run
E       schedule__blocks(nc, a, s, stream, vs, vc, vt, full)
E     File "src/schedule.py:31, in schedule__blocks
E       siglip_start__run(nc, a, s, stream, S("b_q"), finish)
E     File "src/siglip/start.py:20, in siglip_start__run
E       siglip_entry__norms(nc, a, s, stream)
E     File "src/siglip/entry.py:47, in siglip_entry__norms
E       common_vectors__spread(nc, a, range(4), a["brow"][:, 0:4, :], a["normS"], loaded, (s.tab_pe, 0), (s.tab_act, 0))
E     File "src/common/vectors.py:52, in common_vectors__spread
E       nc.scalar.copy(out[:, j : j + k, :], ps[:, 0 : k * W].rearrange("p (i w) -> p i w", i=k)).then_inc(act[0], 1)
E   Current Instruction Traceback:
E     File "test_sim_stack_siglip_confl_internlm.py", line 1161, in test_tile_stack_siglip_confl_internlm
E       _rtest()
E     File "test_sim_stack_siglip_confl_internlm.py", line 867, in test_tile_stack_siglip_confl_internlm
E       _ret = tile_stack_siglip_confl_internlm_kernel(tc, ins, outs)
E     File "src/main.py:6, in tile_stack_siglip_confl_internlm_kernel
E       schedule__run(tc, ins, outs)
E     File "src/schedule.py:149, in schedule__run
E       schedule__blocks(nc, a, s, stream, vs, vc, vt, full)
E     File "src/schedule.py:31, in schedule__blocks
E       siglip_start__run(nc, a, s, stream, S("b_q"), finish)
E     File "src/siglip/start.py:22, in siglip_start__run
E       siglip_entry__residual(nc, a, s)
E     File "src/siglip/entry.py:56, in siglip_entry__residual
E       i = nc.tensor.matmul(ps[32 * g : 32 * g + 32, :], a["ident"][r, r], a["x64"][r, siglip_config__W * g : siglip_config__W * g + siglip_config__W], start=True, stop=True, skip_group_check=True)
E   (The other workers' errors are in this exception's `raised`, and on stderr.)
1 failed
~~~

## Why

In the changed src/siglip/entry.py, norms calls spread, in which Activation copies banks 0 to 3 into normS, and residual then has PE write banks 0 and 1. PE's wait for tab_act 4 in residual puts the four copies ahead of those writes. The changed kernel passed with this wait; with it alone removed, worker 1 raised PsumBankConflict: nothing ordered PE's write to bank 0 after Activation's earlier read of it in spread. The runs do not isolate the change's other orders, such as those of bank 2 or of the renumbered loads.

In both passing versions PE waited, before residual's matmuls, for an Activation count covering earlier reads of the banks they write, qk_act for banks 5 and 6 before and tab_act for banks 0 and 1 after, and the run without the tab_act wait failed.

Read before the verdict: src/schedule.py:1-80, src/common/vectors.py:1-65, src/common/plan.py:1-80, src/siglip/qkv.py:1-80, src/siglip/entry.py:1-56, src/prologue.py:1-60, src/common/attention.py:1-80, src/common/stream.py:1-40, src/confl/conv.py:10-62.
